# Will this change to a Trainium2 kernel pass its check?

The kernel runs 4 model parts in a row (lintf, samvit, mingru, tinystar) on the 8 cores of one Trainium2 chip. It is written with Tile and Bass and kept as a source tree under src/, which a build step joins into one file. The check builds it, runs it in the instruction-level simulator with the race detector on, and compares the outputs with a reference. The source before the change passes.

## The change

~~~diff
--- a/src/common/banks.py
+++ b/src/common/banks.py
@@ -18,9 +18,9 @@
             for k in ks:
                 for m in range(lo, hi):
                     opens, closes = self.fresh and k == ks[0] and m == lo, last and k == ks[-1] and m == hi - 1
-                    chain(self.env, ps[:, m - lo, :], [(w[:, k, m * 128 : (m + 1) * 128], rhs(k))], opens, closes)
+                    inst = chain(self.env, ps[:, m - lo, :], [(w[:, k, m * 128 : (m + 1) * 128], rhs(k))], opens, closes)
         self.fresh = False
-        return self
+        return inst
     def copy(self, out):
         (a, lo, mid), (b, _, hi) = self.parts
         self.env.nc.scalar.copy(out[:, lo:mid, :], a[:])
--- a/src/common/mlp.py
+++ b/src/common/mlp.py
@@ -3,20 +3,38 @@
 from src.common.matmuls import chain, tile_bias
 GELU = mybir.ActivationFunctionType.Gelu_apprx_tanh
 BANK = 512
-def up_gelu(env, hid, h, rhs, w, bias, kt, lane="ring"):
-    nc, tc = env.nc, env.tc
-    _, tiles, n = hid.shape
-    per = min(BANK // n, tiles)
-    cuts = [(g, min(g + per, tiles)) for g in range(0, tiles, per)]
-    banks = [env.arena.bank([128, hi - lo, n], F32, "psU", lane) for lo, hi in cuts]
-    full, empty = env.semaphore("mlp_full"), env.semaphore("mlp_empty")
-    reads = [h, w, bias, env.consts["ident"]]
-    with tc.tile_critical(name="up_gelu", done={(full, len(cuts)): reads, (empty, len(cuts)): [hid] + banks}):
-        for i, ((lo, hi), ps) in enumerate(zip(cuts, banks)):
-            tile_bias(env, ps[:], bias[:], (lo, hi))
+class UpGelu:
+    def __init__(self, env, hid, h, rhs, w, bias, lane="ring"):
+        self.env, self.hid, self.rhs, self.w, self.bias, self.kt = env, hid, rhs, w, bias, w.shape[1]
+        _, tiles, self.n = hid.shape
+        per = min(BANK // self.n, tiles)
+        self.cuts = [(g, min(g + per, tiles)) for g in range(0, tiles, per)]
+        self.banks = [env.arena.bank([128, hi - lo, self.n], F32, "psU", lane) for lo, hi in self.cuts]
+        self.full, self.empty = env.semaphore("mlp_full"), env.semaphore("mlp_empty")
+        reads = [h, w, bias, env.consts["ident"]]
+        self.done = {(self.full, len(self.cuts)): reads, (self.empty, len(self.cuts)): [hid] + self.banks}
+    def trace(self):
+        nc = self.env.nc
+        for i, ((lo, hi), ps) in enumerate(zip(self.cuts, self.banks)):
+            tile_bias(self.env, ps[:], self.bias[:], (lo, hi))
             for m in range(lo, hi):
-                last = chain(env, ps[:, m - lo, :], [(w[:, k, m * 128 : (m + 1) * 128], rhs(k)) for k in range(kt)], first=False, last=m == hi - 1)
-            last.then_inc(full, 1)
-            nc.scalar.wait_ge(full, i + 1)
-            nc.scalar.activation(hid[:, lo:hi, :], ps[:], GELU).then_inc(empty, 1)
+                pairs = [(self.w[:, k, m * 128 : (m + 1) * 128], self.rhs(k)) for k in range(self.kt)]
+                last = chain(self.env, ps[:, m - lo, :], pairs, first=False, last=m == hi - 1)
+            last.then_inc(self.full, 1)
+            nc.scalar.wait_ge(self.full, i + 1)
+            nc.scalar.activation(self.hid[:, lo:hi, :], ps[:], GELU).then_inc(self.empty, 1)
+def up_gelu(env, up):
+    with env.tc.tile_critical(name="up_gelu", done=up.done):
+        up.trace()
+def up_gelu_down(env, up, w_down, banks):
+    summed = env.semaphore("mlp_summed")
+    up.done[(up.empty, len(up.cuts))] = up.banks
+    done = up.done | {(summed, 1): [w_down, up.hid] + [ps for ps, _, _ in banks.parts]}
+    with env.tc.tile_critical(name="up_gelu_down", done=done):
+        up.trace()
+        banks.open()
+        for i, (lo, hi) in enumerate(up.cuts):
+            env.nc.tensor.wait_ge(up.empty, i + 1)
+            last = banks.add(w_down, lambda k: up.hid[:, k, :], range(lo, hi), last=hi == up.cuts[-1][1])
+        last.then_inc(summed, 1)
 
--- a/src/common/pair_mlp.py
+++ b/src/common/pair_mlp.py
@@ -14,20 +14,24 @@
     def swap(self, env):
         own, other = env[f"{self.tag}.h_own"], env[f"{self.tag}.h_other"]
         env.exchange.route(other[:], lambda rank: [(rank ^ 1, other[:], own[:])])
-    def run(self, env, hidden, w_down, b_down, x1, y, lane="ring"):
+    def run(self, env, first, down, x1, y, lane="ring", through=None):
         nc, tag = env.nc, self.tag
-        own, other = env[f"{tag}.h_own"], env[f"{tag}.h_other"]
-        hids = [env[f"{tag}.hid{s}"] for s in range(2)]
-        hidden(env, own, hids[0], lane)
+        hids, other = [env[f"{tag}.hid{s}"] for s in range(2)], env[f"{tag}.h_other"]
+        first(env[f"{tag}.h_own"], hids[0])
         yield None
-        hidden(env, other, hids[1], lane)
+        if through:
+            banks = Banks(env, self.kt, self.n, lane)
+            through(other, hids[1], banks)
+        else:
+            first(other, hids[1])
+            banks = Banks(env, self.kt, self.n, lane)
+            down(hids[1], banks, False)
         yield None
         part, landed = env[f"{tag}.part"], env[f"{tag}.part_other"]
-        banks = Banks(env, self.kt, self.n, lane).open().add(w_down, lambda k: hids[1][:, k, :], range(self.ht))
-        yield None
         ready = banks.copy(part)
         env.exchange.route(landed[:], lambda rank: [(rank ^ 1, landed[:], part[:])])
-        banks = Banks(env, self.kt, self.n, lane).open(b_down).add(w_down, lambda k: hids[0][:, k, :], range(self.ht))
+        banks = Banks(env, self.kt, self.n, lane)
+        down(hids[0], banks, True)
         yield ready
         banks.add_to(x1, x1, ADD)
         yield None
--- a/src/common/stream.py
+++ b/src/common/stream.py
@@ -1,6 +1,6 @@
 from dataclasses import dataclass
 from concourse import mybir
-RING = 4
+RING = 3
 MB = 1 << 20
 @dataclass
 class Piece:
--- a/src/lintf/mlp.py
+++ b/src/lintf/mlp.py
@@ -1,8 +1,12 @@
-from src.common.mlp import up_gelu
-from src.lintf.config import KT, MLP
+from src.common.mlp import UpGelu, up_gelu, up_gelu_down
+from src.lintf.config import HT, MLP
 def mlp(env, half, lane):
-    def hidden(env, h, hid, lane):
-        up_gelu(env, hid, h, lambda k: h[:, k, :], env["lintf.w_mup"], env["lintf.b_mup"], KT, lane)
-    w, b = env["lintf.w_mdown"], env["lintf.b_mdown"]
-    yield from MLP[half].run(env, hidden, w, b[:], env[f"lintf.x1_{half}"][:], env[f"lintf.y{half}"][:], lane)
+    w_down, bias = env["lintf.w_mdown"], env["lintf.b_mdown"]
+    def up(h, hid):
+        return UpGelu(env, hid, h, lambda k: h[:, k, :], env["lintf.w_mup"], env["lintf.b_mup"], lane)
+    def down(hid, banks, own):
+        banks.open(bias[:] if own else None).add(w_down, lambda k: hid[:, k, :], range(HT))
+    through = (lambda h, hid, banks: up_gelu_down(env, up(h, hid), w_down, banks)) if half == 0 else None
+    x1, y = env[f"lintf.x1_{half}"], env[f"lintf.y{half}"]
+    yield from MLP[half].run(env, lambda h, hid: up_gelu(env, up(h, hid)), down, x1[:], y[:], lane, through)
 
--- a/src/mingru/mlp.py
+++ b/src/mingru/mlp.py
@@ -4,9 +4,9 @@
 from src.common.matmuls import chain
 from src.mingru.config import HT, KT, MLP, N
 ALU = mybir.AluOpType
-def gated(env, h, hid, lane):
+def gated(env, h, hid):
     nc, act = env.nc, env["mingru.act"]
-    ps = env.arena.bank([128, 2, HT, N], F32, "psU", lane)
+    ps = env.arena.bank([128, 2, HT, N], F32, "psU")
     for i, name in enumerate(("w_mgate", "w_mup")):
         w = env[f"mingru.{name}"]
         for m in range(HT):
@@ -15,6 +15,9 @@
     nc.vector.scalar_tensor_tensor(act[:], act[:], 1.0, ps[:, 0], ALU.add, ALU.mult)
     nc.vector.scalar_tensor_tensor(hid[:], act[:], 0.5, ps[:, 1], ALU.mult, ALU.mult)
 def mlp(env):
-    for i, ready in enumerate(MLP.run(env, gated, env["mingru.w_mdown"], None, env["mingru.x1"][:], env["mingru.y"][:])):
+    def down(hid, banks, own):
+        banks.open().add(env["mingru.w_mdown"], lambda k: hid[:, k, :], range(HT))
+    steps = MLP.run(env, lambda h, hid: gated(env, h, hid), down, env["mingru.x1"][:], env["mingru.y"][:])
+    for i, ready in enumerate(steps):
         env.at(f"mingru.mlp{i}", ready)
 
--- a/src/samvit/mlp.py
+++ b/src/samvit/mlp.py
@@ -1,9 +1,13 @@
-from src.common.mlp import up_gelu
-from src.samvit.config import KT, MLP
+from src.common.mlp import UpGelu, up_gelu, up_gelu_down
+from src.samvit.config import HT, MLP
 def mlp(env):
-    def hidden(env, h, hid, lane):
-        up_gelu(env, hid, h, lambda k: h[:, k, :], env["samvit.w_up"], env["samvit.b_up"], KT, lane)
-    w, b = env["samvit.w_down"], env["samvit.b_down"]
-    for i, ready in enumerate(MLP.run(env, hidden, w, b[:], env["samvit.x1"][:], env["samvit.y"][:])):
+    w_down, bias = env["samvit.w_down"], env["samvit.b_down"]
+    def up(h, hid):
+        return UpGelu(env, hid, h, lambda k: h[:, k, :], env["samvit.w_up"], env["samvit.b_up"])
+    def down(hid, banks, own):
+        banks.open(bias[:] if own else None).add(w_down, lambda k: hid[:, k, :], range(HT))
+    through = lambda h, hid, banks: up_gelu_down(env, up(h, hid), w_down, banks)
+    steps = MLP.run(env, lambda h, hid: up_gelu(env, up(h, hid)), down, env["samvit.x1"][:], env["samvit.y"][:], through=through)
+    for i, ready in enumerate(steps):
         env.at(f"samvit.mlp{i}", ready)
 
--- a/src/schedule.py
+++ b/src/schedule.py
@@ -31,14 +31,16 @@
 }
 FEEDS = {
     "lintf.load": 2.4,
-    "lintf.scatter": 0.6,
+    "lintf.scatter": 0.3,
     "lintf.gather": 2.9,
-    "lintf.mlp3": 1.2,
-    "samvit.norm": 4.5,
-    "samvit.swap2": 2.4,
-    "samvit.swap3": 3.3,
-    "samvit.mlp3": 1.2,
+    "lintf.mlp2": 1.2,
+    "samvit.norm": 4.0,
+    "samvit.swap2": 2.0,
+    "samvit.swap3": 3.0,
+    "samvit.mlp2": 1.2,
     "mingru.gather": 2.0,
+    "mingru.scatter": 1.0,
+    "mingru.swap": 1.0,
 }
 JOBS = {
     "rest": lintf_stages.rest,
@@ -58,11 +60,10 @@
     "samvit.swap2": [("rest", 1), ("y0", 2)],
     "samvit.swap3": [("rest", 1)],
     "samvit.mlp0": [("rest", 1), ("mingru", 2)],
-    "samvit.mlp3": [("rest_mlp", 1)],
     "mingru.gather": [("rest_mlp", 3)],
     "mingru.scatter": [("rest_mlp", 1)],
     "mingru.mlp0": [("rest_mlp", 1), ("keys", 1), ("tinystar", 2)],
-    "mingru.mlp3": [("keys", 1)],
+    "mingru.mlp2": [("keys", 1)],
     "tinystar.route": [("keys", 4), ("y0", 2)],
     "tinystar.gather": [("y1", 2), ("y2", 2)],
 }
--- a/src/tinystar/mlp.py
+++ b/src/tinystar/mlp.py
@@ -1,12 +1,12 @@
 from concourse import mybir
 from src.common.arena import F32
 from src.common.matmuls import chain, columns_out, tile_bias
-from src.common.mlp import up_gelu
+from src.common.mlp import UpGelu, up_gelu
 from src.tinystar.config import HT, KT, N, SEQS
 ALU = mybir.AluOpType
 def mlp(env):
     nc, h, hid, part = env.nc, env["tinystar.h2"], env["tinystar.hid"], env["tinystar.part"]
-    up_gelu(env, hid, h, lambda k: h[:, :, k * N : (k + 1) * N], env["tinystar.w_up"], env["tinystar.b_up"], KT)
+    up_gelu(env, UpGelu(env, hid, h, lambda k: h[:, :, k * N : (k + 1) * N], env["tinystar.w_up"], env["tinystar.b_up"]))
     for g in range(2):
         tiles = slice(3 * g, 3 * g + 3)
         ps = env.arena.bank([128, 3, SEQS], F32, "psO")
--- a/src/tinystar/qkv.py
+++ b/src/tinystar/qkv.py
@@ -19,7 +19,8 @@
         nc.vector.tensor_copy(kT[E * odd : E * odd + E, :, KEYS - 1 : KEYS], view)
 def queries(env):
     nc, h, q = env.nc, env["tinystar.h"], env["tinystar.q"]
-    banks = Banks(env, KT, N).open(env["tinystar.b_q"][:]).add(env["tinystar.w_q"], lambda k: h[:, k, :], range(KT))
+    banks = Banks(env, KT, N).open(env["tinystar.b_q"][:])
+    banks.add(env["tinystar.w_q"], lambda k: h[:, k, :], range(KT))
     for seq in range(2):
         heads = q[E * seq : E * seq + E, :, HEADS * seq : HEADS * seq + HEADS].rearrange("p i (m two) -> p two m i", two=2)
         for head in range(2):
~~~

## Review

The change rewrites the MLP critical section, the Banks accumulator, RING from 4 to 3 and the FEEDS budget. How does schedule.py order stages, and what do its JOBS, PLACES and FEEDS hold?

~~~text
$ cat -n src/schedule.py | sed -n '1,80p'
1	from concourse import mybir
2	from src.common import consts
3	from src.common.beside import Beside
4	from src.lintf import config as lintf
5	from src.lintf import load as lintf_load
6	from src.lintf import plan as lintf_plan
7	from src.lintf import stages as lintf_stages
8	from src.mingru import config as mingru
9	from src.mingru import load as mingru_load
10	from src.mingru import plan as mingru_plan
11	from src.mingru import stages as mingru_stages
12	from src.samvit import config as samvit
13	from src.samvit import load as samvit_load
14	from src.samvit import plan as samvit_plan
15	from src.samvit import stages as samvit_stages
16	from src.tinystar import attend as tinystar_attend
17	from src.tinystar import cache as tinystar_cache
18	from src.tinystar import config as tinystar
19	from src.tinystar import load as tinystar_load
20	from src.tinystar import plan as tinystar_plan
21	from src.tinystar import stages as tinystar_stages
22	STEPS = lintf_stages.STEPS + samvit_stages.STEPS + mingru_stages.STEPS + tinystar_stages.STEPS
23	STAGES = [name for name, _ in STEPS]
24	AHEAD = {
25	    "lintf.load": [consts.build],
26	    "lintf.q": [samvit_load.load_small],
27	    "lintf.mlp": [samvit_load.load_bias],
28	    "samvit.norm": [samvit_load.load_output],
29	    "samvit.attend": [mingru_load.load_small, tinystar_load.load_small],
30	    "samvit.qkv": [tinystar_attend.clear],
31	}
32	FEEDS = {
33	    "lintf.load": 2.4,
34	    "lintf.scatter": 0.6,
35	    "lintf.gather": 2.9,
36	    "lintf.mlp3": 1.2,
37	    "samvit.norm": 4.5,
38	    "samvit.swap2": 2.4,
39	    "samvit.swap3": 3.3,
40	    "samvit.mlp3": 1.2,
41	    "mingru.gather": 2.0,
42	}
43	JOBS = {
44	    "rest": lintf_stages.rest,
45	    "rest_mlp": lintf_stages.rest_mlp,
46	    "keys": tinystar_cache.turn_keys,
47	    "samvit": samvit_stages.vectors,
48	    "mingru": mingru_stages.vectors,
49	    "tinystar": tinystar_stages.vectors,
50	    "y0": lintf_stages.sends,
51	    "y1": samvit_stages.sends,
52	    "y2": mingru_stages.sends,
53	}
54	PLACES = {
55	    "lintf.mlp0": [("samvit", 2)],
56	    "samvit.swap1": [("rest", 2)],
57	    "samvit.softmax": [("rest", 1)],
58	    "samvit.swap2": [("rest", 1), ("y0", 2)],
59	    "samvit.swap3": [("rest", 1)],
60	    "samvit.mlp0": [("rest", 1), ("mingru", 2)],
61	    "samvit.mlp3": [("rest_mlp", 1)],
62	    "mingru.gather": [("rest_mlp", 3)],
63	    "mingru.scatter": [("rest_mlp", 1)],
64	    "mingru.mlp0": [("rest_mlp", 1), ("keys", 1), ("tinystar", 2)],
65	    "mingru.mlp3": [("keys", 1)],
66	    "tinystar.route": [("keys", 4), ("y0", 2)],
67	    "tinystar.gather": [("y1", 2), ("y2", 2)],
68	}
69	ORDERED = {mybir.EngineType.PE, mybir.EngineType.Activation, mybir.EngineType.DVE, mybir.EngineType.Pool, mybir.EngineType.SP}
70	SHARDS = lintf.SHARDS | samvit.SHARDS | mingru.SHARDS | tinystar.SHARDS
71	LANDINGS = lintf_plan.LANDINGS + samvit_plan.LANDINGS + mingru_plan.LANDINGS + tinystar_plan.LANDINGS
72	OUTPUTS = lintf.OUT + [samvit.OUT, mingru.OUT, tinystar.OUT]
73	EXCHANGES = 24
74	def slots():
75	    layers = lintf_plan.slots() + samvit_plan.slots() + mingru_plan.slots() + tinystar_plan.slots()
76	    return consts.slots(STAGES[0], STAGES[-1]) + layers
77	def run(env):
78	    for weights in (lintf_load.weights, samvit_load.weights, mingru_load.weights, tinystar_load.weights):
79	        env.stream.add(weights(env))
80	    env.feeds = FEEDS
~~~

New cumulative feeds lie at or below the old ones until mingru.gather. How does stream.py use RING, and what do its queues wait on?

~~~text
$ cat -n src/common/stream.py | sed -n '1,57p'
1	from dataclasses import dataclass
2	from concourse import mybir
3	RING = 4
4	MB = 1 << 20
5	@dataclass
6	class Piece:
7	    slot: str
8	    cut: tuple
9	    src: object
10	    @property
11	    def mb(self):
12	        n = 2 / MB
13	        for d in self.src.shape:
14	            n *= d
15	        return n
16	def matrix(env, slot, name, step=1, parts=1):
17	    view = env.ins[name].rearrange("(k p) n -> p k n", p=128)
18	    k, n = view.shape[1:]
19	    ends = [(i, min(i + step, k)) for i in range(0, k, step)]
20	    cols = [slice(i * n // parts, (i + 1) * n // parts) for i in range(parts)]
21	    return [Piece(slot, (slice(None), slice(a, b), c), view[:, a:b, c]) for a, b in ends for c in cols]
22	class Stream:
23	    def __init__(self, tc, nc):
24	        self.tc, self.nc = tc, nc
25	        self.sems = [tc.alloc_semaphore(f"stream{i}") for i in range(RING)]
26	        self.count, self.gate, self.queue, self.allowance = 0, None, [], 0.0
27	    def add(self, pieces):
28	        self.queue += pieces
29	    def hold(self, inst):
30	        self.gate = inst
31	    def feed(self, env, mb):
32	        self.allowance += mb
33	        group = []
34	        while self.queue and self.queue[0].mb <= self.allowance + 1e-9:
35	            piece = self.queue.pop(0)
36	            self.allowance -= piece.mb
37	            if group and group[0].slot != piece.slot:
38	                self.issue(env[group[0].slot], group)
39	                group = []
40	            group.append(piece)
41	        if group:
42	            self.issue(env[group[0].slot], group)
43	    def issue(self, tile, pieces):
44	        turns = [(self.count + i) % RING for i in range(len(pieces))]
45	        self.count += len(pieces)
46	        done, used = {(self.sems[t], 16 * turns.count(t)): [tile] for t in set(turns)}, [0] * RING
47	        with self.tc.tile_critical(name=f"load{self.count}", done=done):
48	            section = self.tc.active_crit_inst
49	            for t, piece in zip(turns, pieces):
50	                if used[t]:
51	                    self.nc.sync.wait_ge(self.sems[t], 16 * used[t])
52	                used[t] += 1
53	                self.nc.sync.dma_start(tile[piece.cut], piece.src).then_inc(self.sems[t], 16)
54	        if self.gate is not None:
55	            info = mybir.DependencyInfo(mybir.DependencyClass.Sync, mybir.DependencyReason.DATA)
56	            self.tc.add_manual_dep(section, self.gate.ins.name, info, reason="the exchange goes first")
57	            self.gate = None
~~~

Hazards named: shared mlp and stream semaphores; the feeds; the entries moved from places mlp3 to mlp2. Which stages does lintf/stages.py list, and which lane and half does each mlp use?

~~~text
$ cat -n src/lintf/stages.py | sed -n '1,51p'
1	from src.common.tables import switch
2	from src.common.warm import warm
3	from src.lintf.config import FIRST_ROWS, MLP, N, OUT, VEC
4	from src.lintf.load import load
5	from src.lintf.mix import mix, query
6	from src.lintf.mlp import mlp
7	from src.lintf.norm import norm_columns, norm_rows
8	from src.lintf.state import parts, total
9	def prepare(env):
10	    load(env)
11	    env.at("lintf.load")
12	    env.nc.gpsimd.memset(env["lintf.v"][:], 1.0)
13	    env.nc.gpsimd.memset(env["lintf.sbd"][:], 0.0)
14	    env.nc.gpsimd.memset(env["lintf.kbd"][:], 0.0)
15	    warm(env, 14)
16	def first_norm(env):
17	    norm_rows(env, lambda: VEC.turn(env))
18	    VEC.widen(env, "lintf_g_m", "lintf_b_m")
19	def queries(env):
20	    query(env)
21	    warm(env, 8)
22	def attention(env):
23	    total(env)
24	    for _ in mix(env, 0, "ring"):
25	        warm(env, 2)
26	def second_part(env):
27	    ready = norm_columns(env, 0, "ring")
28	    MLP[0].swap(env)
29	    env.at("lintf.swap", ready)
30	    switch(env, "gelu")
31	    for i, ready in enumerate(mlp(env, 0, "ring")):
32	        env.at(f"lintf.mlp{i}", ready)
33	    switch(env, "exp")
34	def rest(env):
35	    for _ in mix(env, 1, "side"):
36	        yield
37	    yield
38	    norm_columns(env, 1, "side")
39	    yield
40	    MLP[1].swap(env)
41	    yield
42	def rest_mlp(env):
43	    yield from mlp(env, 1, "side")
44	    yield
45	def sends(env):
46	    for half, at in enumerate(FIRST_ROWS):
47	        yield from OUT[half].send(env, env[f"lintf.y{half}"])
48	def store(env):
49	    for half, at in enumerate(FIRST_ROWS):
50	        OUT[half].store(env, env.outs[0][at : at + 8 * N, :])
51	STEPS = [("lintf.load", prepare), ("lintf.norm", first_norm), ("lintf.kv", parts), ("lintf.q", queries), ("lintf.mix", attention), ("lintf.mlp", second_part)]
~~~

run now yields four times, so mlp2 carries ready. In all of src, which lines define weight streams and dimension constants?

~~~text
$ grep -rnE 'matrix|weights|^(D|HID|N|COLS|E|ROWS|KEYS|SEQS|HEADS|KT|D, .*|.*HID.*) = ' src
src/tinystar/config.py:7:HID = 3072 // 8
src/tinystar/config.py:10:KEYS = PAST + 1
src/tinystar/load.py:2:from src.common.stream import Piece, matrix
src/tinystar/load.py:9:def weights(env):
src/tinystar/load.py:15:        yield from matrix(env, f"tinystar.{w}", f"tinystar_{w}", step)
src/samvit/config.py:5:N, WIN, D, DIN, HEADS, E, HID = 64, 128, 768, 512, 6, 64, 1536
src/samvit/config.py:6:COLS = HEADS * E
src/samvit/load.py:3:from src.common.stream import matrix
src/samvit/load.py:27:def weights(env):
src/samvit/load.py:29:        yield from matrix(env, f"samvit.{w}", f"samvit_{w}", step, parts)
src/schedule.py:78:    for weights in (lintf_load.weights, samvit_load.weights, mingru_load.weights, tinystar_load.weights):
src/schedule.py:79:        env.stream.add(weights(env))
src/common/stream.py:16:def matrix(env, slot, name, step=1, parts=1):
src/mingru/config.py:7:TIME, D, CH, N, HID = 320, 512, 128, 40, 768
src/mingru/load.py:2:from src.common.stream import matrix
src/mingru/load.py:6:def weights(env):
src/mingru/load.py:8:        yield from matrix(env, f"mingru.{w}", f"mingru_{w}", step)
src/lintf/config.py:5:ROWS, N, D, HEADS, E, HID = 128, 64, 512, 8, 64, 1024
src/lintf/load.py:3:from src.common.stream import matrix
src/lintf/load.py:13:def weights(env):
src/lintf/load.py:15:        yield from matrix(env, f"lintf.{w}", f"lintf_{w}", step)
~~~

What do the models' load loops stream, and which callers chain on Banks.add's result?

~~~text
$ grep -rnE 'for w, step|for w.* in |for .*step|Banks\(|\.add\(|up_gelu|gated\(|\.settle\(|\.add_to\(|RING' src
src/tinystar/mlp.py:4:from src.common.mlp import up_gelu
src/tinystar/mlp.py:9:    up_gelu(env, hid, h, lambda k: h[:, :, k * N : (k + 1) * N], env["tinystar.w_up"], env["tinystar.b_up"], KT)
src/tinystar/project.py:5:    banks = Banks(env, KT, N).open(env["tinystar.b_o"][:], lambda m: (eye[:], x[:, :, WRAP[m]]))
src/tinystar/project.py:6:    banks.add(env["tinystar.w_o"], lambda k: mixT[:, k, :], range(KT))
src/tinystar/project.py:7:    banks.settle(env["tinystar.xb"], env["tinystar.x1"])
src/tinystar/load.py:14:    for w, step in (("w_q", 1), ("w_k", 6), ("w_v", 6), ("w_o", 1), ("w_up", 3), ("w_down", 1)):
src/tinystar/qkv.py:22:    banks = Banks(env, KT, N).open(env["tinystar.b_q"][:]).add(env["tinystar.w_q"], lambda k: h[:, k, :], range(KT))
src/samvit/config.py:14:SHARDS = {f"samvit_{w}": (None, "hbm") for w in ("w_q", "w_k", "w_v", "w_up")}
src/samvit/mlp.py:1:from src.common.mlp import up_gelu
src/samvit/mlp.py:5:        up_gelu(env, hid, h, lambda k: h[:, k, :], env["samvit.w_up"], env["samvit.b_up"], KT, lane)
src/samvit/project.py:8:    banks = Banks(env, KT, N).open(env["samvit.b_o"][:], lambda m: (eye[:], x[:, WRAP[m], :]))
src/samvit/project.py:9:    banks.add(w, lambda k: half[:, 0, k, :], range(MT), last=False)
src/samvit/project.py:11:    banks.add(w, lambda k: other[:, k - MT, :], range(MT, KT))
src/samvit/project.py:12:    banks.settle(env["samvit.xb"], env["samvit.x1"])
src/samvit/plan.py:8:    out += MLP.slots(a, end, end) + [Slot(f"samvit.w_{w}", (128, KT, COLS), a, "samvit.qkv") for w in "qkv"]
src/samvit/load.py:28:    for w, step, parts in (("w_q", 3, 1), ("w_k", 3, 1), ("w_v", 3, 1), ("w_up", 1, 2), ("w_down", 1, 1)):
src/schedule.py:78:    for weights in (lintf_load.weights, samvit_load.weights, mingru_load.weights, tinystar_load.weights):
src/schedule.py:79:        env.stream.add(weights(env))
src/schedule.py:83:        for name, step in STEPS:
src/common/beside.py:5:        self.seen.add(place)
src/common/beside.py:6:        for job, steps in self.places.get(place, ()):
src/common/beside.py:7:            for _ in range(steps):
src/common/stream.py:3:RING = 4
src/common/stream.py:19:    ends = [(i, min(i + step, k)) for i in range(0, k, step)]
src/common/stream.py:25:        self.sems = [tc.alloc_semaphore(f"stream{i}") for i in range(RING)]
src/common/stream.py:44:        turns = [(self.count + i) % RING for i in range(len(pieces))]
src/common/stream.py:46:        done, used = {(self.sems[t], 16 * turns.count(t)): [tile] for t in set(turns)}, [0] * RING
src/common/mlp.py:6:def up_gelu(env, hid, h, rhs, w, bias, kt, lane="ring"):
src/common/mlp.py:14:    with tc.tile_critical(name="up_gelu", done={(full, len(cuts)): reads, (empty, len(cuts)): [hid] + banks}):
src/common/pair_mlp.py:26:        banks = Banks(env, self.kt, self.n, lane).open().add(w_down, lambda k: hids[1][:, k, :], range(self.ht))
src/common/pair_mlp.py:30:        banks = Banks(env, self.kt, self.n, lane).open(b_down).add(w_down, lambda k: hids[0][:, k, :], range(self.ht))
src/common/pair_mlp.py:32:        banks.add_to(x1, x1, ADD)
src/mingru/config.py:13:SHARDS = {f"mingru_{w}": (None, ALL) for w in ("w_y", "w_u", "w_f")}
src/mingru/config.py:15:SHARDS |= {f"mingru_{w}": (None, "hbm") for w in ("w_mgate", "w_mup")}
src/mingru/mlp.py:7:def gated(env, h, hid, lane):
src/mingru/project.py:6:    banks = Banks(env, KT, N).open(env["mingru.b_o"][:], lambda m: (eye[:], xr[:, :, m]))
src/mingru/project.py:9:    banks.add(env["mingru.w_o"], lambda r: trails[:, r, :], range(8))
src/mingru/plan.py:8:    out += MLP.slots(a, end, end) + [Slot(f"mingru.w_{w}", (128, KT, CH), a, scan) for w in "yuf"]
src/mingru/load.py:7:    for w, step in (("w_f", 4), ("w_u", 4), ("w_y", 4), ("w_o", 2), ("w_mgate", 1), ("w_mup", 1), ("w_mdown", 2)):
src/build.py:29:            out.add(n.name)
(52 lines in all)
~~~

Samvit streams w_q, w_k, w_v, w_up, w_down. PE now waits on mlp_empty inside a section, and RING of 3 reuses stream semaphores sooner. Which docs pages speak of critical sections, clears and done counts?

~~~text
$ grep -rnE 'critical|done=|sem_clear|cleared|rebase' docs
(library or docs, not printed)
~~~

The grep pointed to docs/trainium-docs/programming-models/02-tile.md lines 118 to 173: the values in done= count from the entry of a section, so sections may share a semaphore. What does done= promise about a tile under a key, and about reuse of a shared semaphore?

~~~text
$ cat -n docs/trainium-docs/programming-models/02-tile.md | sed -n '116,176p'
(library or docs, not printed)
~~~

02-tile.md lines 153 and 157 say that, with done=, Tile raises the value of a wait_ge in the body on a listed semaphore by what that semaphore had counted when the section began, and that later code which depends on how the body uses a listed tile waits for the value under which the tile is listed. In what order and steps does src/lintf/load.py stream the lintf weights?

~~~text
$ cat -n src/lintf/load.py | sed -n '1,15p'
1	from concourse import mybir
2	from src.common.loads import bias_rows, issue, row
3	from src.common.stream import matrix
4	from src.lintf.config import D, FIRST_ROWS, N, VEC
5	def load(env):
6	    nc, ins, x = env.nc, env.ins, env["lintf.x"]
7	    for rank in env.exchange.arms(mybir.EngineType.SP):
8	        for half, start in enumerate(FIRST_ROWS):
9	            at = start + rank * N
10	            nc.sync.dma_start(x[half * N : (half + 1) * N, :], ins["lintf_x"][at : at + N, :])
11	    issue(nc.scalar, VEC.pieces(env) + [row(env, "lintf.kv_bias", f"lintf_b_{b}", i * D) for i, b in enumerate("kv")])
12	    issue(nc.gpsimd, bias_rows(env, "lintf", "b_q", "b_o", "b_mup", "b_mdown"))
13	def weights(env):
14	    for w, step in (("w_k", 2), ("w_v", 2), ("w_q", 2), ("w_o", 2), ("w_mup", 1), ("w_mdown", 2)):
15	        yield from matrix(env, f"lintf.{w}", f"lintf_{w}", step)
~~~

Lintf streams w_k to w_mdown. What pieces does tinystar/load.py stream before its weights?

~~~text
$ cat -n src/tinystar/load.py | sed -n '1,15p'
1	from src.common.loads import bias_rows, issue, row
2	from src.common.stream import Piece, matrix
3	from src.tinystar.config import N, RUN, VEC
4	def load_small(env):
5	    rows = [row(env, "tinystar.v_bias", "tinystar_b_v"), row(env, "tinystar.b_k", "tinystar_b_k")]
6	    issue(env.nc.gpsimd, VEC.pieces(env) + rows + bias_rows(env, "tinystar", "b_q", "b_o", "b_up", "b_down"))
7	def past(cache):
8	    return cache.rearrange("b o (p j) e -> p (b o) j e", p=RUN)
9	def weights(env):
10	    for c in "kv":
11	        view = past(env.ins[f"tinystar_{c}_past"])
12	        for i in range(0, N, 3):
13	            yield Piece(f"tinystar.{c}", (slice(RUN), slice(i, i + 3)), view[:, i : i + 3])
14	    for w, step in (("w_q", 1), ("w_k", 6), ("w_v", 6), ("w_o", 1), ("w_up", 3), ("w_down", 1)):
15	        yield from matrix(env, f"tinystar.{w}", f"tinystar_{w}", step)
~~~

Tinystar streams k and v past first, then the weights. What dimensions in tinystar/config.py set the sizes of its key and value cache?

~~~text
$ cat -n src/tinystar/config.py | sed -n '1,18p'
1	from src.common.outputs import Output
2	from src.common.vectors import Columns
3	L = "tinystar"
4	ALL = ("core_a", "core_b", "hbm")
5	N, PAIRS, PAST, D, DIN, HEADS, E = 12, 6, 704, 768, 512, 12, 64
6	SEQS, FIRST, SENT = 96, 224, 40
7	HID = 3072 // 8
8	KT, HT = D // 128, HID // 128
9	RUN, BLOCKS = 88, 8
10	KEYS = PAST + 1
11	GROUP = 32
12	EPS = "eps5"
13	WRAP = [0, 1, 2, 3, 0, 1]
14	DOUBLED = (0, 1)
15	VEC = Columns(L, {"tinystar_g_a": 6, "tinystar_b_a": 6, "tinystar_g_m": 6, "tinystar_b_m": 6})
16	OUT = Output("tinystar.o", N, D)
17	SHARDS = {f"tinystar_{c}": (ALL, None, None, None) for c in ("k_past", "v_past")}
18	SHARDS |= {"tinystar_w_up": (None, ALL), "tinystar_b_up": (ALL,), "tinystar_w_down": (ALL, None)}
~~~

What does beside.py check for unseen places and unfinished jobs when rest_mlp yields five times?

~~~text
$ cat -n src/common/beside.py | sed -n '1,12p'
1	class Beside:
2	    def __init__(self, jobs, places):
3	        self.jobs, self.places, self.seen = jobs, places, set()
4	    def at(self, place):
5	        self.seen.add(place)
6	        for job, steps in self.places.get(place, ()):
7	            for _ in range(steps):
8	                assert next(self.jobs[job], "end") != "end", f"{job} has no more steps at {place}"
9	    def finish(self):
10	        assert self.seen >= set(self.places), set(self.places) - self.seen
11	        for name, job in self.jobs.items():
12	            assert next(job, "end") == "end", f"{name} is not over"
~~~

Beside.finish demands that each job end: rest_mlp now yields five times and PLACES gives 3 + 1 + 1 steps. How does run in schedule.py end, and does it check the stream's queue, places and engine order?

~~~text
$ cat -n src/schedule.py | sed -n '77,92p'
77	def run(env):
78	    for weights in (lintf_load.weights, samvit_load.weights, mingru_load.weights, tinystar_load.weights):
79	        env.stream.add(weights(env))
80	    env.feeds = FEEDS
81	    env.beside = Beside({name: job(env) for name, job in JOBS.items()}, PLACES)
82	    with env.tc.manual_schedule(engines=ORDERED):
83	        for name, step in STEPS:
84	            for early in AHEAD.get(name, ()):
85	                early(env)
86	            step(env)
87	        env.beside.finish()
88	    assert not env.stream.queue
89	    lintf_stages.store(env)
90	    samvit_stages.store(env)
91	    mingru_stages.store(env)
92	    tinystar_stages.store(env)
~~~

The queue must be empty at schedule.py line 88. The stream total is 4.0 + 6.1875 + 3.625 + 5.625 = 19.4375 MB against 21.0 MB fed.

## Verdict

1. The change fuses, for samvit and lintf half 0, the second GELU and its down product in one section, drops one yield, cuts RING to 3 and refeeds the stream.
2. Hidden tile: Tile formerly made the down matmuls wait for mlp_empty to reach the count under which the hidden tile is listed. Now PE waits on mlp_empty at i + 1 before reading tiles lo to hi. By 02-tile.md lines 147 to 157, with done=, a listed semaphore's count at entry is added to the body's own wait_ge, and an increment of that semaphore (other than one from another core, line 174) is held back until the count of the section before is complete. The hidden tile, w_down and psO finish at mlp_summed, psU at mlp_empty: closed.
3. Stream: each DMA on a reused semaphore waits for the one before, and sections share it by the same rule. samvit.w_down ends at 10.1875 MB, within the 10.8 fed by samvit.norm. The total of 19.4375 lies within the 20.0 fed by mingru.scatter: closed.
4. Steps: rest_mlp yields 5 times for 5 steps at 3 places; mlp2 carries ready: closed.
5. Weightiest risk: PE blocking on ACT inside the section. ACT's GELU waits on matmuls already ahead on PE, so likely no cycle. Lines 13 and 14 of mingru/mlp.py and the keys job were not opened; both are weighed as small.

Forecast: passes.

## The check

~~~text
tile_stack_lintf_samvit_mingru_tinystar.py: 55 modules, 1567 lines
Relative error of output 0 in the simulator: 3.032e-03
Relative error of output 1 in the simulator: 4.171e-03
Relative error of output 2 in the simulator: 5.275e-03
Relative error of output 3 in the simulator: 5.823e-03
1 passed
~~~

## What the pass rests on

The changed kernel passed with relative errors from 3.032e-03 to 5.823e-03, so the forecast held. The wait of PE on up.empty in up_gelu_down likely carries the most weight, since Tile adds no waits between the instructions of one body. How do the lines of mlp.py read now, and does that wait occur once?

~~~text
$ cat -n src/common/mlp.py | sed -n '1,40p'
1	from concourse import mybir
2	from src.common.arena import F32
3	from src.common.matmuls import chain, tile_bias
4	GELU = mybir.ActivationFunctionType.Gelu_apprx_tanh
5	BANK = 512
6	class UpGelu:
7	    def __init__(self, env, hid, h, rhs, w, bias, lane="ring"):
8	        self.env, self.hid, self.rhs, self.w, self.bias, self.kt = env, hid, rhs, w, bias, w.shape[1]
9	        _, tiles, self.n = hid.shape
10	        per = min(BANK // self.n, tiles)
11	        self.cuts = [(g, min(g + per, tiles)) for g in range(0, tiles, per)]
12	        self.banks = [env.arena.bank([128, hi - lo, self.n], F32, "psU", lane) for lo, hi in self.cuts]
13	        self.full, self.empty = env.semaphore("mlp_full"), env.semaphore("mlp_empty")
14	        reads = [h, w, bias, env.consts["ident"]]
15	        self.done = {(self.full, len(self.cuts)): reads, (self.empty, len(self.cuts)): [hid] + self.banks}
16	    def trace(self):
17	        nc = self.env.nc
18	        for i, ((lo, hi), ps) in enumerate(zip(self.cuts, self.banks)):
19	            tile_bias(self.env, ps[:], self.bias[:], (lo, hi))
20	            for m in range(lo, hi):
21	                pairs = [(self.w[:, k, m * 128 : (m + 1) * 128], self.rhs(k)) for k in range(self.kt)]
22	                last = chain(self.env, ps[:, m - lo, :], pairs, first=False, last=m == hi - 1)
23	            last.then_inc(self.full, 1)
24	            nc.scalar.wait_ge(self.full, i + 1)
25	            nc.scalar.activation(self.hid[:, lo:hi, :], ps[:], GELU).then_inc(self.empty, 1)
26	def up_gelu(env, up):
27	    with env.tc.tile_critical(name="up_gelu", done=up.done):
28	        up.trace()
29	def up_gelu_down(env, up, w_down, banks):
30	    summed = env.semaphore("mlp_summed")
31	    up.done[(up.empty, len(up.cuts))] = up.banks
32	    done = up.done | {(summed, 1): [w_down, up.hid] + [ps for ps, _, _ in banks.parts]}
33	    with env.tc.tile_critical(name="up_gelu_down", done=done):
34	        up.trace()
35	        banks.open()
36	        for i, (lo, hi) in enumerate(up.cuts):
37	            env.nc.tensor.wait_ge(up.empty, i + 1)
38	            last = banks.add(w_down, lambda k: up.hid[:, k, :], range(lo, hi), last=hi == up.cuts[-1][1])
39	        last.then_inc(summed, 1)
~~~

Where in src are the paired hidden tiles named?

~~~text
$ grep -rnE '\.hid|wait_ge' src
src/tinystar/mlp.py:8:    nc, h, hid, part = env.nc, env["tinystar.h2"], env["tinystar.hid"], env["tinystar.part"]
src/tinystar/plan.py:39:        Slot("tinystar.hid", (128, HT, SEQS), "tinystar.mlp", "tinystar.mlp"),
src/common/stream.py:51:                    self.nc.sync.wait_ge(self.sems[t], 16 * used[t])
src/common/mlp.py:8:        self.env, self.hid, self.rhs, self.w, self.bias, self.kt = env, hid, rhs, w, bias, w.shape[1]
src/common/mlp.py:24:            nc.scalar.wait_ge(self.full, i + 1)
src/common/mlp.py:25:            nc.scalar.activation(self.hid[:, lo:hi, :], ps[:], GELU).then_inc(self.empty, 1)
src/common/mlp.py:32:    done = up.done | {(summed, 1): [w_down, up.hid] + [ps for ps, _, _ in banks.parts]}
src/common/mlp.py:37:            env.nc.tensor.wait_ge(up.empty, i + 1)
src/common/mlp.py:38:            last = banks.add(w_down, lambda k: up.hid[:, k, :], range(lo, hi), last=hi == up.cuts[-1][1])
src/common/pair_mlp.py:13:        return out + [Slot(f"{self.tag}.hid{s}", hid, first, last) for s in range(2)]
src/common/pair_mlp.py:19:        hids, other = [env[f"{tag}.hid{s}"] for s in range(2)], env[f"{tag}.h_other"]
~~~

Line 37 of src/common/mlp.py holds the one wait of PE on up.empty, and the grep for wait_ge shows lines 24 and 37 as the waits of that file. Does the kernel fail when line 37 alone is taken away, and by a bad read or by the race detector?

Line 37 of src/common/mlp.py makes PE wait until ACT has written tiles lo to hi of up.hid (line 25) before the down matmuls read them (line 38). Tile adds no waits between instructions of one body, so nothing else orders this pair. Without the line PE runs from the up matmuls straight into the down matmuls, while ACT has only just been released by mlp_full. PE should then read a hidden tile of the lintf pair that is still unwritten, or still holds another tensor's bytes.

~~~diff
--- a/src/common/mlp.py
+++ b/src/common/mlp.py
@@ -34,7 +34,6 @@
         up.trace()
         banks.open()
         for i, (lo, hi) in enumerate(up.cuts):
-            env.nc.tensor.wait_ge(up.empty, i + 1)
             last = banks.add(w_down, lambda k: up.hid[:, k, :], range(lo, hi), last=hi == up.cuts[-1][1])
         last.then_inc(summed, 1)
 
~~~

Bad read: the build should pass, and the simulator should stop at a down matmul of lintf half 0 that reads uninitialized or conflicting bytes of the second hidden tile, before ACT writes it; a data race is the less likely outcome.

~~~text
tile_stack_lintf_samvit_mingru_tinystar.py: 55 modules, 1566 lines
E   concourse.bass_interp.WorkerFailure: Worker process crashed during simulation: 1 (exit code 1), 3 (exit code 1), 4 (exit code 1), 5 (exit code 1), 6 (exit code 1), 7 (exit code 1), 8 (exit code 1)
E   Worker 1 raised RuntimeError: Attempt to read data for sbuf tensor lintf_m0_hid1_2262 (id: 79) accessed memory that's potentially conflicting with
E     - lintf_w_k_664 (debug: Some(OpDebugInfo(OpDebugInfoData { op_name: None, tensorizer_id: None, filename: Some("tile_stack_lintf_samvit_mingru_tinystar.py"), lineno: Some(54), bass_funcname: Some("common_arena__Arena.__getitem__"), kernel_name: Some("test_tile_stack_lintf_samvit_mingru_tinystar:timed_kernel"), 
E    [len(self.mem_ids) = 199]
E   caused by RuntimeError: in instruction I-2355: OpDebugInfo(OpDebugInfoData { op_name: None, tensorizer_id: None, filename: Some("tile_stack_lintf_samvit_mingru_tinystar.py"), lineno: Some(284), bass_funcname: Some("common_matmuls__chain"), kernel_name: Some("test_tile_stack_lintf_samvit_mingru_tinystar:timed_kernel"), 
E   (The other workers' errors are in this exception's `raised`, and on stderr.)
1 failed
~~~

## Why

In up_gelu_down of src/common/mlp.py, ACT writes tiles lo to hi of up.hid and increments mlp_empty; on line 37 PE waits for count i + 1 before its down matmuls read those tiles. By 02-tile.md, Tile adds no waits between the instructions of a tile_critical body. The changed kernel passed. With line 37 alone taken away, worker 1 failed in an instruction issued from chain: its read of lintf_m0_hid1 met memory potentially conflicting with lintf_w_k. The runs do not isolate RING = 3, the new FEEDS, the moved places or the done= keys.

In these runs, down matmuls on hidden tiles from ACT's GELU held when ordered behind the write, across the section's edge where they stood outside it and by a wait on mlp_empty where they shared it, and failed without that wait.

Read before the verdict: src/schedule.py:1-80, src/common/stream.py:1-57, src/lintf/stages.py:1-51, docs/trainium-docs/programming-models/02-tile.md:116-176, src/lintf/load.py:1-15, src/tinystar/load.py:1-15, src/tinystar/config.py:1-18, src/common/beside.py:1-12, src/schedule.py:77-92.
